# Will this change to a Trainium2 kernel pass its check?

The kernel runs 3 model parts in a row (loftr, citri, dsdec) on the 8 cores of one Trainium2 chip. It is written with Tile and Bass and kept as a source tree under src/, which a build step joins into one file. The check builds it, runs it in the instruction-level simulator with the race detector on, and compares the outputs with a reference. The source before the change passes.

## The change

~~~diff
--- a/src/citri/conv.py
+++ b/src/citri/conv.py
@@ -11,9 +11,9 @@
     x = k["xT_hi" if c > 1 else "xT_lo"][:, c % 2, :]
     wait(nc.tensor, *ready)
     return s.pe(chain(k, out, [(x[:, j:j + ROWS], diag(k, c)[:, j, :]) for j in range(TAPS)], shared=True))
-def normed(k, s, low, high):
+def normed(k, s):
     nc, stat = k.nc, k["cstat"]
-    root = norms.statistics(k, s, [k.bank(b) for b in BANKS], k["cstats"], stat[:, 0:2], EPS, [(low,), (high,)])
+    root = norms.statistics(k, s, [k.bank(b) for b in BANKS], k["cstats"], stat[:, 0:2], EPS)
     wait(nc.vector, root)
     shift = s.dve(nc.vector.tensor_scalar(stat[:, 2:3], stat[:, 0:1], stat[:, 1:2], -1.0, ALU.mult, ALU.mult))
     rows = [k["un"][:, 4 * i:4 * i + 4, :].rearrange("p c e -> p (c e)") for i in range(2)]
--- a/src/citri/plan.py
+++ b/src/citri/plan.py
@@ -16,8 +16,8 @@
         Slot("diag_a", (128, 2, TAPS, 256), BF16, "wa", 0, "taps", "conv"),
         Slot("diag_b", (128, 2, TAPS, 256), BF16, "diag", 0, "taps", "conv"),
         Slot("un", (128, CHUNKS, 128), BF16, w, 0, "conv", "conv"),
-        Slot("cstats", (128, 12), F32, w, 23040, "conv", "conv"),
-        Slot("cstat", (128, 3), F32, w, 23104, "conv", "conv"),
+        Slot("cstats", (128, 12), F32, w, 32320, "conv", "conv"),
+        Slot("cstat", (128, 3), F32, w, 32384, "conv", "conv"),
         Slot("hTc", (128, CHUNKS, 128), BF16, w, 2048, "conv", "up"),
         Slot("hidc", (128, HIDDEN, 2, ROWS + 1), BF16, w, 4096, "up", "own_gate"),
         Slot("hsum32", (128, 2 * HIDDEN), F32, c, 4192, "up", "up"),
--- a/src/citri/run.py
+++ b/src/citri/run.py
@@ -1,8 +1,18 @@
-from src.citri import mlp
+from src.citri import conv, mlp
 from src.common import warm
 from src.common.names import ACT
 from src.common.sync import Section
 from src.dsdec import cache
+def norm(k):
+    with Section(k, "citri_norm", pe="lat1 ident ones un perm w_up0 b0 b1 b2 b3 b4 b5", act="cstat un hTc vecs2 latT b1 b4 b5",
+                 dve="cstats cstat un hTc vecs2 b0 b3", pool="cstat half") as s:
+        for i, bank in ((2, 4), (3, 5)):
+            cache.piece(k, s, i, "act", (), bank)
+        warm.spin(k, 3, bank=2)
+        normed = conv.normed(k, s)
+        for mark in normed:
+            s.early(mark, "b6 b7")
+        s.pe(mlp.begin(k, conv.turned(k, s, *normed)))
 def hidden(k):
     k.rest = mlp.Rest(k)
     with Section(k, "citri_mlp", pe="hTc hTp hidc ysum w_sq w_up0 w_up1 w_down0 w_down1 lat2 ident b0 b1 b2 b3 b4 b5 b6 b7",
--- a/src/dsdec/load.py
+++ b/src/dsdec/load.py
@@ -20,6 +20,8 @@
     return by_heads(k, "w_uk") + whole(k, "w_kv", "dsdec_w_kv")
 def merge(k):
     return by_heads(k, "w_uv") + whole(k, "w_od", "dsdec_w_o")
+def ffn(k):
+    return halves(k, "w_gate", "dsdec_w_gate") + halves(k, "w_upd", "dsdec_w_up")
 def last(k):
     down, at, out = k.ins["dsdec_w_down"][:, :].rearrange("(r x) n -> x r n", r=8), 0, []
     for m, size in enumerate(PIECES):
--- a/src/loftr/run.py
+++ b/src/loftr/run.py
@@ -1,5 +1,4 @@
 from src.citri import conv, taps
-from src.citri import mlp as citri_mlp
 from src.common import vectors, warm
 from src.common.names import ACT
 from src.common.sync import Section
@@ -31,13 +30,12 @@
         warm.spin(k, 8, bank=4)
 def middle(k):
     with Section(k, "loftr_middle",
-                 pe="land_state ident sx qT mixa mixb mixT pick bias1 x2na x2nb h2T hidT xT_lo xT_hi un perm lat0 lat1 ones vec_rows2 "
-                    "w_up0 b0 b1 b2 b3",
-                 act="primed half sx mixT x2a x2b h2T hidT xT_hi edges cstat un hTc vecs2 latT b0 b1 b2 b3",
-                 dve="sx inv mixa mixb mixT stats statsb stat_a stat_b x2na x2nb h2T x2a x2b ident taps diag_a xT_lo edges "
-                     "cstats cstat un hTc vecs2 b0 b1 b2 b3",
-                 pool="stat_a stat_b cstat half xT_lo xT_hi x48s") as s:
+                 pe="ident sx qT mixa mixb mixT pick bias1 h2T hidT xT_lo xT_hi lat0 ones vec_rows2 b0 b1 b2 b3",
+                 act="primed half sx mixT h2T hidT xT_hi edges vecs2 latT b0 b1 b2 b3",
+                 dve="sx inv mixa mixb mixT stats statsb stat_a stat_b x2na x2nb h2T ident taps diag_a xT_lo edges vecs2 b0 b1 b2 b3",
+                 pool="stat_a stat_b half xT_lo xT_hi x48s") as s:
         state_in = state.run(k, s)
+        s.early(("pe", s.count["pe"]), "land_state")
         warm.prime(k, s, ACT.Gelu_apprx_tanh)
         warm.spin(k, 3, bank=6)
         mixed = mix.run(k, s, state_in, lambda: warm.spin(k, 5, bank=6))
@@ -46,9 +44,10 @@
             for i, bank in ((0, 4), (1, 3)):
                 cache.piece(k, s, i, "act", (), bank)
             later = vectors.turn(k, s, vectors.SECOND, "vec_rows2", "vecs2", 2)
-            warm.spin(k, 4, bank=6)
+            warm.spin(k, 2, bank=6)
             return later
         h2, x2 = attn_out.run(k, s, mixed, behind_output)
+        s.early(("pe", s.count["pe"]), "x2na x2nb")
         warm.spin(k, 2, bank=6)
         hidden = mlp.up(k, s, h2)
         diag = taps.by_dve(k, s, 0)
@@ -60,20 +59,11 @@
         turned, high = handover.run(k, s, 1, y["a", 1], y["b", 1])
         for half, ready in enumerate((low, high)):
             handover.kept(k, s, half, ready)
-        first = conv.convolve(k, s, 1)
-        s.early(first, "diag_a")
+        s.early(x2, "x2a x2b")
+        s.early(y["b", 1], "x2a x2b y0a y0b b4 b5 b7")
+        s.early(turned, "y0a y0b")
+        s.early(high, "b4 b5")
+        s.early(conv.convolve(k, s, 1), "diag_a b6")
         conv.convolve(k, s, 2, high)
-        last = conv.convolve(k, s, 3)
-        s.early(last, "diag_b b4 b5 b6 b7")
-        for i, bank in ((2, 3), (3, 5)):
-            cache.piece(k, s, i, "act", (), bank)
-        warm.spin(k, 3, bank=4)
-        normed = conv.normed(k, s, first, last)
-        for mark in (y["b", 1], high):
-            s.early(mark, "b4 b5")
-        for mark in normed:
-            s.early(mark, "b6 b7")
-        s.early(s.pe(citri_mlp.begin(k, conv.turned(k, s, *normed))), "b2")
-        for mark in (turned, y["b", 1]):
-            s.early(mark, "y0a y0b")
+        s.early(conv.convolve(k, s, 3), "diag_b b4 b5 b7")
 
--- a/src/outputs.py
+++ b/src/outputs.py
@@ -13,8 +13,8 @@
 def send_y1(k, sem):
     rows_to_first(k, sem, [(lambda r, odd=odd: k.rows1[r, odd::2, :], k["y1"][64 - 64 * odd:128 - 64 * odd, :]) for odd in range(2)],
                   [k.rows1])
-def store_y1(k):
-    for q in range(4):
+def store_y1(k, half):
+    for q in (2 * half, 2 * half + 1):
         store(k, k.outs[1][256 * q:256 * q + 256, :], k.rows1[2 * q:2 * q + 2])
 def store_y2(k):
     for half, engine in enumerate((k.nc.sync, k.nc.scalar)):
--- a/src/schedule.py
+++ b/src/schedule.py
@@ -60,11 +60,12 @@
     k.stream.group("tables", k.nc.sync, tables)
     k.stream.run("stream_citri", up + lat[1] + rest + lat[2] + dsdec_load.query(k))
     loftr.middle(k)
-    with_partner(k, 7, [(k["hTp"][:, c:c + 2, :], k["hTc"][:, c:c + 2, :]) for c in range(0, 8, 2)])
     from_first(k, 2, flat(k, "x48"), lambda r: flat(k, "x48s"))
     outputs.send_y0(k, 5)
+    citri.norm(k)
+    with_partner(k, 7, [(k["hTp"][:, c:c + 2, :], k["hTc"][:, c:c + 2, :]) for c in range(0, 8, 2)])
     k.stream.pause("hTc")
-    k.stream.run("stream_query", dsdec_load.keys(k) + lat[3] + lat[4] + lat[5] + dsdec_load.rotations(k) + dsdec_load.merge(k))
+    k.stream.run("stream_query", dsdec_load.keys(k) + lat[3] + lat[4] + lat[5] + dsdec_load.rotations(k))
     citri.hidden(k)
     gather(k, 1, k["land_sq"][:, :], k["msg_sq"][:, :], "R p f -> S (R p) f")
     from_pair(k, 3, lambda rank: k["land_kept"][:, rank, :], lambda rank, r: k["yk" if rank else "y48s"][:, r, :])
@@ -74,31 +75,33 @@
     follow(k, k.nc.gpsimd, "y48")
     with_partner(k, 6, [(k["land_yk"][:, :, :], k["yk"][:, :, :]), (k["land_yr"][:, :, :], k["yr"][:, :, :])], last=True)
     k.stream.pause("y48")
-    k.stream.run("stream_gate", dsdec_load.halves(k, "w_gate", "dsdec_w_gate"))
+    k.stream.run("stream_merge", dsdec_load.merge(k))
 def last_layer(k):
     dsdec.query(k)
     scatter(k, 0, k["land_q"][:, :, :], k["msg_q"][:, :, :])
     scatter(k, 1, k["land_k"][:, :, :], k["kvs"][:, :], "R (S j) f -> S j R f")
     dsdec.wait_for_queries(k)
     k.stream.pause("msg_q")
-    k.stream.run("stream_upd", dsdec_load.halves(k, "w_upd", "dsdec_w_up"))
+    k.stream.run("stream_ffn", dsdec_load.ffn(k))
+    outputs.store_y0(k)
     follow(k, k.nc.gpsimd, "land_q")
     outputs.send_y1(k, 7)
     dsdec.fill(k, "hidTd", "x2hi", "x2lo")
     dsdec.score(k)
     dsdec.attend(k)
     scatter(k, 2, k["land_c"][:, :, :], k["msg_c"][:, :, :])
+    k.stream.pause("msg_c")
+    outputs.store_y1(k, 0)
     dsdec.values(k)
     gather(k, 3, k["land_m"][:, :, :], flat(k, "mixTd"))
+    k.stream.pause("mixTd")
+    outputs.store_y1(k, 1)
     dsdec.out(k)
     gather(k, 4, k["land_x"][:, :, :], flat(k, "msg_x"))
     k.stream.pause("x2lo")
     k.stream.run("stream_last", dsdec_load.last(k))
-    outputs.store_y0(k)
     dsdec.ffn_up(k)
     gather(k, 5, k["land_h"][:, :, :], flat(k, "hidTd"))
-    k.stream.pause("hidTd")
-    outputs.store_y1(k)
     dsdec.ffn_down(k)
     gather(k, 6, k["land_y"][:, :, :], k["ys"][:, :], last=True)
     for engine in (k.nc.sync, k.nc.scalar):
~~~

## Review

The diff moves cstats and cstat in src/citri/plan.py from offsets 23040 and 23104 to 32320 and 32384. Which other slots does that file place in the same region, and from which section to which section do they live?

~~~text
$ cat -n src/citri/plan.py | sed -n '1,60p'
1	from src.citri.config import CHUNKS, HALF, HIDDEN, KEPT, ROWS, TAPS
2	from src.common.arena import Slot
3	from src.common.names import BF16, F32
4	def slots():
5	    w, c = "work", "const"
6	    halves = (128, HALF // 2, 138)
7	    out = [Slot(f"w_up{i}", (128, CHUNKS, 512), BF16, "cup", 8192 * i, "load", "up") for i in range(2)]
8	    out += [Slot(f"w_down{i}", (128, 4, 1024), BF16, "cdown", 8192 * i, "load", "own_gate") for i in range(2)]
9	    kept, rest = (128, CHUNKS, KEPT), (128, CHUNKS, ROWS - KEPT)
10	    out += [Slot(name, shape, BF16, "cdown", at, first, last) for name, shape, at, first, last in (
11	        ("hTp", (128, CHUNKS, ROWS), 16384, "load", "up"), ("yk", kept, 18432, "down", "own_gate"), ("yr", rest, 19200, "down", "own_gate"),
12	        ("land_yk", kept, 20480, "load", "own_gate"), ("land_yr", rest, 21248, "load", "own_gate"))]
13	    return out + [
14	        Slot("xT_lo", halves, BF16, w, 15712, "handover", "own_gate"),
15	        Slot("xT_hi", halves, BF16, w, 16288, "handover", "own_gate"),
16	        Slot("diag_a", (128, 2, TAPS, 256), BF16, "wa", 0, "taps", "conv"),
17	        Slot("diag_b", (128, 2, TAPS, 256), BF16, "diag", 0, "taps", "conv"),
18	        Slot("un", (128, CHUNKS, 128), BF16, w, 0, "conv", "conv"),
19	        Slot("cstats", (128, 12), F32, w, 23040, "conv", "conv"),
20	        Slot("cstat", (128, 3), F32, w, 23104, "conv", "conv"),
21	        Slot("hTc", (128, CHUNKS, 128), BF16, w, 2048, "conv", "up"),
22	        Slot("hidc", (128, HIDDEN, 2, ROWS + 1), BF16, w, 4096, "up", "own_gate"),
23	        Slot("hsum32", (128, 2 * HIDDEN), F32, c, 4192, "up", "up"),
24	        Slot("ysum", (128, CHUNKS, 2), BF16, c, 2752, "down", "down"),
25	        Slot("msg_sq", (2, 128), F32, w, 31616, "down", "down"),
26	        Slot("land_sq", (16, 128), F32, w, 30080, "load", "pool"),
27	        Slot("bias16", (128, CHUNKS), BF16, c, 7232, "up", "pool"),
28	        Slot("sq_bias", (128, 1), F32, c, 7264, "pool", "pool"),
29	        Slot("y1", (128, 1024), BF16, w, 10240, "citri_out", "y1_out"),
30	        Slot("squeezed", (128, 1), BF16, w, 12288, "pool", "pool"),
31	        Slot("yg", (128, CHUNKS, ROWS), BF16, w, 18944, "own_gate", "own_gate"),
32	        Slot("y48s", (128, CHUNKS, KEPT), BF16, w, 23552, "down", "own_gate"),
33	        Slot("x48s", (128, HALF, KEPT), BF16, w, 24320, "handover", "conv"),
34	        Slot("x48", (128, HALF, KEPT), BF16, w, 29696, "load", "kept"),
35	        Slot("y48", (128, CHUNKS, KEPT), BF16, w, 30720, "load", "kept"),
36	        Slot("my_y48", (128, KEPT), BF16, w, 31488, "pool", "kept"),
37	        Slot("land_kept", (128, 2, KEPT), BF16, w, 32128, "load", "kept"),
38	        Slot("half_ls", (128, CHUNKS), F32, c, 2784, "up", "pool"),
39	        Slot("gate", (128, CHUNKS), F32, w, 24704, "pool", "kept"),
40	        Slot("gls", (128, CHUNKS), F32, w, 24736, "pool", "own_gate"),
41	        Slot("w_sq", (128, CHUNKS, 128), BF16, "gate", 0, "load", "pool"),
42	        Slot("w_ex", (128, 1024), BF16, "gate", 2048, "load", "pool"),
43	    ]
~~~

The file places land_kept at 32128 in work, directly under the new cstats offset, with un at 0 and x48s at 24320 live to conv and hTc at 2048 live to up; KEPT was not shown. Which slots elsewhere lie near 32320, how large is work, and what are KEPT and the order of section names?

~~~text
$ grep -rnE '3[0-9]{4}|KEPT.*= *[0-9]|"conv"|work"[:,] *[0-9(]|"handover"|"taps"|Region|PHASES|STEPS' src
src/citri/config.py:5:KEPT = 48
src/citri/mlp.py:44:    out = [k.bank(b)[:, 0:HALF * 2 * (KEPT + 1)].rearrange("p (c b t) -> p c b t", c=HALF, b=2) for b in FIRST]
src/citri/mlp.py:48:            m = nc.tensor.matmul(out[c // HALF][:, c % HALF], block(k, i, c), k["hidc"][:, i, :, 0:KEPT + 1], start=i + c % HALF == 0,
src/citri/plan.py:14:        Slot("xT_lo", halves, BF16, w, 15712, "handover", "own_gate"),
src/citri/plan.py:15:        Slot("xT_hi", halves, BF16, w, 16288, "handover", "own_gate"),
src/citri/plan.py:16:        Slot("diag_a", (128, 2, TAPS, 256), BF16, "wa", 0, "taps", "conv"),
src/citri/plan.py:17:        Slot("diag_b", (128, 2, TAPS, 256), BF16, "diag", 0, "taps", "conv"),
src/citri/plan.py:18:        Slot("un", (128, CHUNKS, 128), BF16, w, 0, "conv", "conv"),
src/citri/plan.py:19:        Slot("cstats", (128, 12), F32, w, 23040, "conv", "conv"),
src/citri/plan.py:20:        Slot("cstat", (128, 3), F32, w, 23104, "conv", "conv"),
src/citri/plan.py:21:        Slot("hTc", (128, CHUNKS, 128), BF16, w, 2048, "conv", "up"),
src/citri/plan.py:25:        Slot("msg_sq", (2, 128), F32, w, 31616, "down", "down"),
src/citri/plan.py:26:        Slot("land_sq", (16, 128), F32, w, 30080, "load", "pool"),
src/citri/plan.py:33:        Slot("x48s", (128, HALF, KEPT), BF16, w, 24320, "handover", "conv"),
src/citri/plan.py:35:        Slot("y48", (128, CHUNKS, KEPT), BF16, w, 30720, "load", "kept"),
src/citri/plan.py:36:        Slot("my_y48", (128, KEPT), BF16, w, 31488, "pool", "kept"),
src/citri/plan.py:37:        Slot("land_kept", (128, 2, KEPT), BF16, w, 32128, "load", "kept"),
src/citri/taps.py:10:            taps = k["taps"][:, :].rearrange("p (j h c) -> p j h c", j=TAPS, h=2)[:, :, h, c:c + 1]
src/citri/taps.py:17:            m = k.nc.vector.tensor_scalar(diag(k, c)[:, j, 128 * h:128 * h + 128], k["ident"][:, :], k["taps"][:, tap:tap + 1],
src/schedule.py:15:ORDER = ["load", "norm_in", "keys", "cache", "query", "taps", "state", "mix", "attn_out", "mlp", "handover", "conv", "uk", "uk_out",
src/schedule.py:28:    k.stream.group("taps", nc.scalar, vectors.taps(k))
src/common/arena.py:6:    "work": 32 * KB,
src/common/vectors.py:18:        Slot("tap_rows", (128, 128), BF16, c, 3072, "load", "taps"),
src/common/vectors.py:21:        Slot("taps", (128, TAPS), F32, c, 3840, "load", "mlp"),
src/loftr/run.py:21:        s.early(vectors.turn(k, s, vectors.TAPS, "tap_rows", "taps", 7, early), "taps")
src/dsdec/plan.py:11:                                          ("w_upd", HID, "conv", "ffn_up")) for i in range(2)]
src/dsdec/plan.py:16:        Slot("w_kv", (128, CHUNKS, KV), BF16, "wa", 12288, "conv", "project"),
src/dsdec/plan.py:17:        Slot("w_uk", (128, LATC, OWN_HEADS, 128), BF16, "wa", 30720, "conv", "uk"),
src/dsdec/plan.py:18:        Slot("ukT", (128, OWN_HEADS, 512), BF16, "wa", 30720, "uk_out", "absorb"),
src/dsdec/plan.py:20:        Slot("w_uv", (128, LATC, OWN_HEADS, 128), BF16, "wa", 25856, "conv", "mix_d"),
~~~

KEPT is 48, so land_kept takes 32128 plus 2*48*2 bytes and ends at 32320; work is 32 KB, so both moved tiles fit above it, and the ORDER line starts at src/schedule.py:15. Slots with computed offsets stay open. How does schedule.py build the arena, and which calls surround the new citri.norm?

~~~text
$ cat -n src/schedule.py | sed -n '1,80p'
1	from src import outputs
2	from src.citri import load as citri_load
3	from src.citri import plan as citri_plan
4	from src.citri import run as citri
5	from src.citri import taps
6	from src.common import consts, vectors
7	from src.common.exchange import follow, from_first, from_pair, gather, open_links, scatter, with_partner
8	from src.common.stream import Stream
9	from src.dsdec import load as dsdec_load
10	from src.dsdec import plan as dsdec_plan
11	from src.dsdec import run as dsdec
12	from src.loftr import load as loftr_load
13	from src.loftr import plan as loftr_plan
14	from src.loftr import run as loftr
15	ORDER = ["load", "norm_in", "keys", "cache", "query", "taps", "state", "mix", "attn_out", "mlp", "handover", "conv", "uk", "uk_out",
16	         "up", "down", "pool", "kept", "project", "absorb", "own_gate", "fresh", "scores", "context", "citri_out", "y1_out",
17	         "mix_d", "merge", "ffn_up", "ffn_down", "end"]
18	def slots():
19	    return consts.slots() + vectors.slots() + loftr_plan.slots() + citri_plan.slots() + dsdec_plan.slots()
20	def loads(k):
21	    nc, table = k.nc, consts.tables(k.nc)
22	    consts.load_cast(k, table)
23	    k.rank = nc.partition_id()
24	    own, side = loftr_load.rows(k)
25	    k.stream.group("rows_own", nc.sync, own)
26	    k.stream.group("rows_side", nc.scalar, side)
27	    k.stream.group("vectors_early", nc.sync, vectors.rows(k, "vec_rows", vectors.EARLY))
28	    k.stream.group("taps", nc.scalar, vectors.taps(k))
29	    k.stream.group("bias_early", nc.scalar, vectors.bias_rows(k, "bias"))
30	    k.stream.group("bias_next", nc.scalar, vectors.bias_rows(k, "bias1"))
31	    k.stream.run("stream_loftr", loftr_load.weights(k, "w_k", "w_v", "w_q", "w_o"))
32	    k.stream.group("vectors_late", nc.sync, vectors.rows(k, "vec_rows2", vectors.LATE)
33	                   + vectors.bias_rows(k, "bias2"))
34	    loftr_load.fills(k)
35	    consts.permutation(k)
36	    return consts.rest(k, table) + dsdec_load.constants(k)
37	def run(k):
38	    with k.tc.manual_schedule():
39	        k.stream = Stream(k)
40	        outputs.landings(k)
41	        landings = [k[n][:] for n in ("land_state", "land_sq", "x48", "land_kept", "y48", "hTp", "land_yk", "land_yr")] + [k.rows0, k.tail0]
42	        with open_links(k, landings, 8) as k.links:
43	            first_layers(k)
44	        landings = [k[n][:] for n in ("land_q", "land_k", "land_c", "land_m", "land_x", "land_h", "land_y")]
45	        with open_links(k, landings + [k.rows1], 8) as k.links:
46	            last_layer(k)
47	def flat(k, name):
48	    return k[name][:, :, :].rearrange("p c t -> p (c t)")
49	def first_layers(k):
50	    tables = loads(k)
51	    loftr.front(k)
52	    taps.by_pool(k, 2)
53	    gather(k, 0, k["land_state"][:, :, :], k["part"][:, :])
54	    taps.by_pool(k, 3)
55	    loftr.queries(k)
56	    taps.by_pool(k, 1)
57	    k.stream.pause("part")
58	    lat, (up, rest) = dsdec_load.cache(k), citri_load.weights(k)
59	    k.stream.run("stream_mlp", lat[0] + loftr_load.weights(k, "w_mup", "w_mdown"))
60	    k.stream.group("tables", k.nc.sync, tables)
61	    k.stream.run("stream_citri", up + lat[1] + rest + lat[2] + dsdec_load.query(k))
62	    loftr.middle(k)
63	    with_partner(k, 7, [(k["hTp"][:, c:c + 2, :], k["hTc"][:, c:c + 2, :]) for c in range(0, 8, 2)])
64	    from_first(k, 2, flat(k, "x48"), lambda r: flat(k, "x48s"))
65	    outputs.send_y0(k, 5)
66	    k.stream.pause("hTc")
67	    k.stream.run("stream_query", dsdec_load.keys(k) + lat[3] + lat[4] + lat[5] + dsdec_load.rotations(k) + dsdec_load.merge(k))
68	    citri.hidden(k)
69	    gather(k, 1, k["land_sq"][:, :], k["msg_sq"][:, :], "R p f -> S (R p) f")
70	    from_pair(k, 3, lambda rank: k["land_kept"][:, rank, :], lambda rank, r: k["yk" if rank else "y48s"][:, r, :])
71	    dsdec.fill(k, "hT1", "sqT", "q32", "p32")
72	    dsdec.beside_sums(k)
73	    gather(k, 4, k["y48"][:, :, :], k["my_y48"][:, :])
74	    follow(k, k.nc.gpsimd, "y48")
75	    with_partner(k, 6, [(k["land_yk"][:, :, :], k["yk"][:, :, :]), (k["land_yr"][:, :, :], k["yr"][:, :, :])], last=True)
76	    k.stream.pause("y48")
77	    k.stream.run("stream_gate", dsdec_load.halves(k, "w_gate", "dsdec_w_gate"))
78	def last_layer(k):
79	    dsdec.query(k)
80	    scatter(k, 0, k["land_q"][:, :, :], k["msg_q"][:, :, :])
~~~

The new section citri_norm in src/citri/run.py uses Section from src.common.sync and calls s.early with a list of tiles. What do Section and early do: which marks does a tile carry after a section, and which engine waits at its start?

~~~text
$ cat -n src/common/sync.py | sed -n '1,70p'
1	ENGINES = ("pe", "act", "dve", "pool")
2	def lines(tc):
3	    return {e: tc.alloc_semaphore(f"line_{e}") for e in ENGINES}
4	class Section:
5	    def __init__(self, k, name, **uses):
6	        self.k, self.uses, self.done = k, uses, {}
7	        self.count, self.marks = dict.fromkeys(ENGINES, 0), 0
8	        self.guard = k.tc.tile_critical(name=name, done=self.done)
9	    def __enter__(self):
10	        self.guard.__enter__()
11	        return self
12	    def __exit__(self, *error):
13	        if error[0] is None:
14	            for e, names in self.uses.items():
15	                assert self.count[e], f"{e} has no mark"
16	                self.early((self.k.lines[e], self.count[e]), names)
17	            assert all(e in self.uses for e in ENGINES if self.count[e]), "an engine's tensors are not listed"
18	        return self.guard.__exit__(*error)
19	    def early(self, mark, names):
20	        mark = (self.k.lines.get(mark[0], mark[0]), mark[1]) if isinstance(mark[0], str) else mark
21	        self.done.setdefault(mark, []).extend(self.k[n][:] for n in names.split())
22	    def _mark(self, engine, inst):
23	        self.marks += 1
24	        inst.then_inc(self.k.lines[engine], self.marks - self.count[engine])
25	        self.count[engine] = self.marks
26	        return self.k.lines[engine], self.marks
27	    def pe(self, inst):
28	        return self._mark("pe", inst)
29	    def act(self, inst):
30	        return self._mark("act", inst)
31	    def dve(self, inst):
32	        return self._mark("dve", inst)
33	    def pool(self, inst):
34	        return self._mark("pool", inst)
35	def wait(engine, *marks):
36	    for sem, count in marks:
37	        engine.wait_ge(sem, count)
~~~

schedule.py shows citri.norm will stand after two transfers, from_first of x48s and outputs.send_y0, ahead of with_partner on hTc; sync.py shows Section counts marks from zero and hands a done table to tile_critical. How does the library use done, enter waits, and reset the line semaphores?

~~~text
$ grep -rnE 'tile_critical|[^a-z]done[^a-z]' lib/concourse
(library or docs, not printed)
~~~

The grep pointed to tile_critical with its done table at lib/concourse/tile_rust.pyi lines 849 to 854. Those lines did not yet show the rules. What does done promise for a listed tile, what about tiles unlisted, and are the semaphores cleared between two sections?

~~~text
$ cat -n lib/concourse/tile_rust.pyi | sed -n '847,926p'
(library or docs, not printed)
~~~

Those stub lines gave only the signature of tile_critical, so the rules of done stay open. The diff drops the arguments low and high that carried marks into conv.normed. What does src/citri/conv.py read and write, in which banks, and with which waits between engines in convolve, normed and turned?

~~~text
$ cat -n src/citri/conv.py | sed -n '1,50p'
1	from src.citri.config import EPS, ROWS, TAPS, chunk
2	from src.citri.taps import diag
3	from src.common import norms, turn
4	from src.common.matmul import chain
5	from src.common.names import ACT, ALU
6	from src.common.sync import wait
7	from src.common.vectors import of
8	BANKS, TURNED = (6, 7), (0, 1, 3)
9	def convolve(k, s, c, *ready):
10	    nc, out = k.nc, k.bank(BANKS[c // 2])[:, 256 * (c % 2):256 * (c % 2) + 256]
11	    x = k["xT_hi" if c > 1 else "xT_lo"][:, c % 2, :]
12	    wait(nc.tensor, *ready)
13	    return s.pe(chain(k, out, [(x[:, j:j + ROWS], diag(k, c)[:, j, :]) for j in range(TAPS)], shared=True))
14	def normed(k, s, low, high):
15	    nc, stat = k.nc, k["cstat"]
16	    root = norms.statistics(k, s, [k.bank(b) for b in BANKS], k["cstats"], stat[:, 0:2], EPS, [(low,), (high,)])
17	    wait(nc.vector, root)
18	    shift = s.dve(nc.vector.tensor_scalar(stat[:, 2:3], stat[:, 0:1], stat[:, 1:2], -1.0, ALU.mult, ALU.mult))
19	    rows = [k["un"][:, 4 * i:4 * i + 4, :].rearrange("p c e -> p (c e)") for i in range(2)]
20	    a = norms.centre(k, s, rows[0], k.bank(BANKS[0]), stat)
21	    wait(nc.scalar, shift)
22	    b = s.act(nc.scalar.activation(rows[1], k.bank(BANKS[1]), ACT.Identity, bias=stat[:, 2:3], scale=stat[:, 1:2]))
23	    return a, b
24	def turned(k, s, *ready):
25	    nc, done = k.nc, {}
26	    places = [(TURNED[0], q) for q in range(4)] + [(TURNED[1], q) for q in range(3)] + [(TURNED[2], 0)]
27	    for bank, ready_q, engine in ((TURNED[0], ready[0], nc.vector), (TURNED[1], ready[1], nc.scalar), (TURNED[2], (), nc.vector)):
28	        wait(nc.tensor, *([ready_q] if ready_q else ()))
29	        mine = [n for n, (b, _) in enumerate(places) if b == bank]
30	        for n in mine:
31	            out = k.bank(bank)[:, 128 * places[n][1]:128 * places[n][1] + 128]
32	            m = nc.tensor.matmul(out, k["un"][:, n, :], k["perm"][:, :], start=True, stop=True)
33	        wait(engine, s.pe(m))
34	        affine = turn.affine_act if engine is nc.scalar else turn.affine_dve
35	        for n in mine:
36	            i, at = chunk(n), 128 * places[n][1]
37	            done[n] = i, affine(k, s, k["hTc"][:, i, :], k.bank(bank)[:, at:at + 128], of(k, "citri_g_a0", i), of(k, "citri_b_a0", i))
38	    return [done[n] for n in (0, 4, 1, 5, 2, 6, 3, 7)]
~~~

conv.py shows statistics reading banks 6 and 7, turned writing banks 0, 1 and 3, and hTc leaving through affine marks; the diff now hands banks 4 to 7 to a second section by early marks. In src/loftr/run.py, which engine's marks are x2, y, turned and high, and where are these banks used?

~~~text
$ cat -n src/loftr/run.py | sed -n '28,82p'
28	                 dve="vecs b_q1 qm qe qT b2 b3") as s:
29	        query.run(k, s)
30	        attn_out.start(k)
31	        warm.spin(k, 8, bank=4)
32	def middle(k):
33	    with Section(k, "loftr_middle",
34	                 pe="land_state ident sx qT mixa mixb mixT pick bias1 x2na x2nb h2T hidT xT_lo xT_hi un perm lat0 lat1 ones vec_rows2 "
35	                    "w_up0 b0 b1 b2 b3",
36	                 act="primed half sx mixT x2a x2b h2T hidT xT_hi edges cstat un hTc vecs2 latT b0 b1 b2 b3",
37	                 dve="sx inv mixa mixb mixT stats statsb stat_a stat_b x2na x2nb h2T x2a x2b ident taps diag_a xT_lo edges "
38	                     "cstats cstat un hTc vecs2 b0 b1 b2 b3",
39	                 pool="stat_a stat_b cstat half xT_lo xT_hi x48s") as s:
40	        state_in = state.run(k, s)
41	        warm.prime(k, s, ACT.Gelu_apprx_tanh)
42	        warm.spin(k, 3, bank=6)
43	        mixed = mix.run(k, s, state_in, lambda: warm.spin(k, 5, bank=6))
44	        def behind_output():
45	            warm.spin(k, 1, bank=6)
46	            for i, bank in ((0, 4), (1, 3)):
47	                cache.piece(k, s, i, "act", (), bank)
48	            later = vectors.turn(k, s, vectors.SECOND, "vec_rows2", "vecs2", 2)
49	            warm.spin(k, 4, bank=6)
50	            return later
51	        h2, x2 = attn_out.run(k, s, mixed, behind_output)
52	        warm.spin(k, 2, bank=6)
53	        hidden = mlp.up(k, s, h2)
54	        diag = taps.by_dve(k, s, 0)
55	        y = {("a", 0): mlp.down(k, s, "a", 0, hidden), ("b", 0): mlp.down(k, s, "b", 0, ready=[x2]), ("a", 1): mlp.down(k, s, "a", 1)}
56	        _, low = handover.run(k, s, 0, y["a", 0], y["b", 0])
57	        y["b", 1] = mlp.down(k, s, "b", 1)
58	        s.early(("pe", s.count["pe"]), "w_o w_mup w_mdown")
59	        conv.convolve(k, s, 0, low, diag)
60	        turned, high = handover.run(k, s, 1, y["a", 1], y["b", 1])
61	        for half, ready in enumerate((low, high)):
62	            handover.kept(k, s, half, ready)
63	        first = conv.convolve(k, s, 1)
64	        s.early(first, "diag_a")
65	        conv.convolve(k, s, 2, high)
66	        last = conv.convolve(k, s, 3)
67	        s.early(last, "diag_b b4 b5 b6 b7")
68	        for i, bank in ((2, 3), (3, 5)):
69	            cache.piece(k, s, i, "act", (), bank)
70	        warm.spin(k, 3, bank=4)
71	        normed = conv.normed(k, s, first, last)
72	        for mark in (y["b", 1], high):
73	            s.early(mark, "b4 b5")
74	        for mark in normed:
75	            s.early(mark, "b6 b7")
76	        s.early(s.pe(citri_mlp.begin(k, conv.turned(k, s, *normed))), "b2")
77	        for mark in (turned, y["b", 1]):
78	            s.early(mark, "y0a y0b")
~~~

loftr/run.py shows y from mlp.down, x2 from attn_out.run and high from handover.run, but not their engines. Now x2a and x2b are released by x2 and y b 1 alone. Which lines read or write x2a, x2b, y0a, y0b and x2na, which engines, and what defaults has norms.statistics?

~~~text
$ grep -rnE '"x2|x2\[|x2a|x2b|"y0|y0a|def statistics|def down|def begin|"land_state"|s\.(dve|act|pool)\(.*x2|for (x|e|m|q) in ready|for .* in zip\(.*ready|def piece|"x2n' src
src/citri/mlp.py:12:def begin(k, ready):
src/outputs.py:4:    shapes = (("y0_rows", 128, 512), ("y0_tail", 32, 512), ("y1_rows", 128, 1024))
src/outputs.py:9:    rows_to_first(k, sem, [(lambda r: k.rows0[r], k["y0a"][:, :]), (lambda r: k.tail0[r], k["y0b"][0:32, :])], [k.rows0, k.tail0])
src/schedule.py:41:        landings = [k[n][:] for n in ("land_state", "land_sq", "x48", "land_kept", "y48", "hTp", "land_yk", "land_yr")] + [k.rows0, k.tail0]
src/schedule.py:53:    gather(k, 0, k["land_state"][:, :, :], k["part"][:, :])
src/schedule.py:87:    dsdec.fill(k, "hidTd", "x2hi", "x2lo")
src/schedule.py:95:    k.stream.pause("x2lo")
src/common/stream.py:4:def pieces(slot, out, source):
src/common/norms.py:3:def statistics(k, s, pieces, stats, out, eps, ready=()):
src/loftr/handover.py:12:        nc.tensor.transpose(ps[:, c, 0:ROWS], k["y0a"][:, cols], k["ident"][:, :])
src/loftr/handover.py:13:        m = nc.tensor.transpose(ps[:, c, ROWS:ROWS + SIDE], k["y0b"][0:SIDE, cols], k["ident"][0:SIDE, 0:SIDE])
src/loftr/mlp.py:22:def down(k, s, t, half, hidden=(), ready=()):
src/loftr/mlp.py:31:    return s.dve(nc.vector.tensor_tensor(k["y0" + t][0:rows, cols], out, k["x2" + t][0:rows, cols], ALU.add))
src/loftr/state.py:9:    m = s.pe(chain(k, out, [(k["ident"][:, :], k["land_state"][:, r, :]) for r in range(CORES)]))
src/loftr/plan.py:14:        Slot("land_state", (128, 8, LAND), BF16, w, 7392, "load", "state"),
src/loftr/plan.py:21:        Slot("x2a", (128, 512), F32, w, 19136, "attn_out", "mlp"),
src/loftr/plan.py:22:        Slot("x2b", (128, 512), F32, w, 21184, "attn_out", "mlp"),
src/loftr/plan.py:37:        Slot("x2na", (128, 512), BF16, w, 2048, "attn_out", "attn_out"),
src/loftr/plan.py:38:        Slot("x2nb", (128, 512), BF16, w, 3072, "attn_out", "attn_out"),
src/loftr/plan.py:41:        Slot("y0a", (128, 512), BF16, w, 13600, "mlp", "pool"),
src/loftr/plan.py:42:        Slot("y0b", (128, 512), BF16, w, 14656, "mlp", "pool"),
src/loftr/run.py:36:                 act="primed half sx mixT x2a x2b h2T hidT xT_hi edges cstat un hTc vecs2 latT b0 b1 b2 b3",
src/loftr/run.py:37:                 dve="sx inv mixa mixb mixT stats statsb stat_a stat_b x2na x2nb h2T x2a x2b ident taps diag_a xT_lo edges "
src/loftr/run.py:78:            s.early(mark, "y0a y0b")
src/loftr/attn_out.py:23:    a, b = norm_in.normed(k, s, k.bank(BANKS["a"]), k.bank(BANKS["b"])[0:SIDE, :], k["x2na"][:, :], k["x2nb"][0:SIDE, :],
src/loftr/attn_out.py:28:    h2 = norm_in.turned(k, s, k["x2na"], k["x2nb"], k["h2T"], "loftr_g_m", "loftr_b_m", (0, 1), a, b)
src/loftr/attn_out.py:33:        m = s.act(nc.scalar.copy(k["x2" + t][0:rows, :], k.bank(BANKS[t])[0:rows, :]))
src/dsdec/absorb.py:9:        s.pool(k.nc.gpsimd.memset(k[name][:, :, TOKENS:PAD] if name in ("hT1", "sqT", "x2hi", "x2lo") else k[name][:], 0.0))
src/dsdec/merge.py:29:    full = s.dve(v.tensor_tensor(k["x2f"][:, :, :], out, k["xsel"][:, :, :], ALU.add))
src/dsdec/merge.py:31:    s.dve(v.tensor_copy(k["x2hi"][:, :, 0:TOKENS], k["msg_x"][:, :, :]))
src/dsdec/merge.py:33:    s.dve(v.tensor_tensor(k["x2lo"][:, :, 0:TOKENS], k["x2f"][:, :, :], k["msg_x"][:, :, :], ALU.subtract))
src/dsdec/plan.py:49:        Slot("x2f", (128, 2, TOKENS), F32, d, 14528, "merge", "merge"),
src/dsdec/plan.py:50:        Slot("x2hi", (128, 2, PAD), BF16, d, 14912, "fresh", "ffn_down"),
src/dsdec/plan.py:51:        Slot("x2lo", (128, 2, PAD), BF16, d, 15168, "fresh", "ffn_down"),
src/dsdec/ffn.py:58:    for term in ("x2hi", "x2lo"):
src/dsdec/ffn.py:61:                               start=term == "x2hi", stop=False, skip_group_check=True)
src/dsdec/ffn.py:62:def down(k, s):
src/dsdec/cache.py:24:def piece(k, s, i, engine, last=(), bank=None):
~~~

loftr/mlp.py:31 shows one vector add per down call reading x2 and writing y0, so y b 1 follows the earlier vector adds; norms.py:3 shows ready defaults to an empty tuple; x2na and x2nb lie under hTc. In src/citri/mlp.py, which banks and marks does begin use, and what continues them?

~~~text
$ cat -n src/citri/mlp.py | sed -n '1,60p'
1	from src.citri.config import CHUNKS, HALF, HIDDEN, KEPT, ROWS
2	from src.common.matmul import chain
3	from src.common.names import ACT, ALU, AX
4	from src.common.sync import wait
5	from src.common.vectors import add_bias_turned, of
6	UP = (2, 3, 4, 5)
7	FIRST, SUMS, REST = (6, 7), 0, (2, 4)
8	OWN, PARTNER = 0, 1
9	def constants(k, s):
10	    s.dve(k.nc.vector.tensor_scalar(k["half_ls"][:, :], of(k, "citri_ls0", 0, CHUNKS), 0.5, None, ALU.mult))
11	    s.dve(k.nc.vector.tensor_copy(k["bias16"][:, :], of(k, "citri_b_down0", 0, CHUNKS)))
12	def begin(k, ready):
13	    out = k.bank(UP[0])
14	    for n, (c, mark) in enumerate(ready):
15	        wait(k.nc.tensor, mark)
16	        for q in range(4):
17	            m = k.nc.tensor.matmul(out[:, ROWS * q:ROWS * q + ROWS], k["w_up0"][:, c, 128 * q:128 * q + 128], k["hTc"][:, c, :],
18	                                   start=n + q == 0, stop=n == CHUNKS - 1, skip_group_check=True)
19	    return m
20	def up(k, s, who, begun=False):
21	    nc, v, marks, x = k.nc, k.nc.vector, [], k["hTp" if who else "hTc"]
22	    for group in range(2):
23	        out = k.bank(UP[2 * who + group])
24	        for q in range(4 if group or not begun else 0):
25	            m = chain(k, out[:, ROWS * q:ROWS * q + ROWS], [(k[f"w_up{group}"][:, c, 128 * q:128 * q + 128], x[:, c, :])
26	                                                            for c in range(CHUNKS)], shared=True)
27	        if group or not begun:
28	            wait(nc.scalar, s.pe(m))
29	        for pair in range(2):
30	            for q in (2 * pair, 2 * pair + 1):
31	                i = 4 * group + q
32	                m = s.act(nc.scalar.activation(k["hidc"][:, i, who, 1:], out[:, ROWS * q:ROWS * q + ROWS], ACT.Gelu_apprx_tanh,
33	                                               bias=of(k, "citri_b_up0", i)))
34	            part, sums = slice(i - 1, i + 1), k["hsum32"][:, HIDDEN * who + i - 1:HIDDEN * who + i + 1]
35	            wait(v, m)
36	            m = s.dve(v.tensor_reduce(sums, k["hidc"][:, part, who, 1:], AX.X, ALU.add))
37	            wait(v, m)
38	            marks.append(s.dve(v.tensor_copy(k["hidc"][:, part, who, 0:1], sums.unsqueeze(2))))
39	    return marks
40	def block(k, i, c):
41	    return k[f"w_down{i // 4}"][:, i % 4, 128 * c:128 * c + 128]
42	def first(k, s, own, partner):
43	    nc, v, sq = k.nc, k.nc.vector, k.bank(SUMS)[0:2, 0:128]
44	    out = [k.bank(b)[:, 0:HALF * 2 * (KEPT + 1)].rearrange("p (c b t) -> p c b t", c=HALF, b=2) for b in FIRST]
45	    for i in range(HIDDEN):
46	        wait(nc.tensor, *((own[i // 2], partner[i // 2]) if i % 2 == 0 else ()))
47	        for c in range(CHUNKS):
48	            m = nc.tensor.matmul(out[c // HALF][:, c % HALF], block(k, i, c), k["hidc"][:, i, :, 0:KEPT + 1], start=i + c % HALF == 0,
49	                                 stop=i == HIDDEN - 1, skip_group_check=True)
50	    wait(v, s.pe(m))
51	    sums = [s.dve(v.tensor_copy(k["ysum"][:, HALF * n:HALF * n + HALF, :], out[n][:, :, :, 0])) for n in range(2)]
52	    wait(nc.tensor, sums[1])
53	    squeezed = s.pe(chain(k, sq, [(k["ysum"][:, c, :], k["w_sq"][:, c, :]) for c in range(CHUNKS)]))
54	    y48 = yk = ()
55	    for n in (1, 0):
56	        own_part, part = slice(HALF * n, HALF * n + HALF), slice(HALF * (1 - n), HALF * (1 - n) + HALF)
57	        bias = of(k, "citri_b_down0", HALF * n, HALF).unsqueeze(2).to_broadcast([128, HALF, KEPT])
58	        wait(nc.scalar, y48 or sums[0])
59	        wait(v, *([yk] if yk else []))
60	        y48 = s.dve(v.tensor_tensor(k["y48s"][:, own_part, :], out[n][:, :, OWN, 1:], bias, ALU.add))
~~~

mlp.py shows begin waits on each hTc mark on the tensor engine and fills bank 2, where the new spin also writes on that engine first. Still open: how the end of loftr_middle orders entry of citri_norm. What do docs/ say of done, entry waits and clearing in tile_critical?

~~~text
$ grep -rnE '`?done=|tile_critical.*(wait|engine|enter|clear|semaphore|done|body|tile)|critical body|body.*(cleared|zeroed|semaphore)' docs
(library or docs, not printed)
~~~

The grep pointed to lines 140 to 180 of docs/trainium-docs/programming-models/02-tile.md: counts start at each section's entry, so sections may share a semaphore. What else do those lines require of values, left-out tensors and entry waits that the split and the early releases could break?

~~~text
$ cat -n docs/trainium-docs/programming-models/02-tile.md | sed -n '135,181p'
(library or docs, not printed)
~~~

The last lines show that with done= body instructions get waits for earlier work on their tensors, and that section counts start at entry. Not read: inside statistics and cache.piece, handover's engines, stream.pause and the exchange bodies. Does the changed kernel pass with these points weighed as open?

## Verdict

1. The change moves normalization, hTc and begin into citri_norm, releases tiles earlier, moves cstats and cstat, and delays loads while reordering transfers and stores.
2. Memory: land_kept ends at 32128 + 2*48*2 = 32320 (plan.py:37). cstats ends at 32320 + 12*4 = 32368, and cstat at 32384 + 3*4 = 32396, inside 32 KB. The old cstat at 23104 lay under x2b, which ends at 21184 + 512*4 = 23232.
3. Waits: normed loses the marks first and last. The diff lists them for b6 and b7, and 02-tile.md:153 gives body instructions of a section with done= waits for earlier work on their tensors. Inside the section, root, shift and the turned waits remain (conv.py:17-33).
4. Counts: Section restarts at zero (sync.py:7), and values count from entry (02-tile.md:147,157), so sharing line semaphores is allowed. No middle mark enters normed.
5. Early releases: the vector adds at loftr/mlp.py:31 read x2, so y b 1 covers the earlier ones. convolve 2 waits for high (conv.py:12), ahead of the last mark, which releases b4, b5 and b7.
6. Bank 2 receives the spin and then begin on the tensor engine; the section's closing mark releases it.
7. Open: the bodies of statistics, piece and handover, and the queue order of moved loads, transfers and stores. A deadlock there weighs most. The printed call order shows no cycle, so passing is likely.

Forecast: passes.

## The check

~~~text
tile_stack_loftr_citri_dsdec.py: 49 modules, 1862 lines
Relative error of output 0 in the simulator: 2.714e-03
Relative error of output 1 in the simulator: 3.296e-03
Relative error of output 2 in the simulator: 4.654e-03
1 passed
~~~

## What the pass rests on

The changed kernel passed with errors below 5e-3, so the diff's done marks now stand in for the two waits that normed lost. How does norms.statistics read each bank, does an empty ready leave it with no wait on the tensor engine, and does any tensor engine wait come first?

~~~text
$ cat -n src/common/norms.py | sed -n '1,40p'
1	from src.common.names import ALU
2	from src.common.sync import wait
3	def statistics(k, s, pieces, stats, out, eps, ready=()):
4	    v, rows = k.nc.vector, out.shape[0]
5	    for i, piece in enumerate(pieces):
6	        wait(v, *(ready[i] if ready else ()))
7	        m = s.dve(v.bn_stats(stats[:, 6 * i:6 * i + 6], piece))
8	    wait(v, m)
9	    m = s.dve(v.bn_aggr(out, stats[:, 0:6 * len(pieces)]))
10	    wait(v, m)
11	    m = s.dve(v.tensor_scalar(out[:, 1:2], out[:, 1:2], eps, None, ALU.add))
12	    return root(k, s, out[:, 1:2], out[:, 1:2], k["half"][0:rows, 0:1], m)
13	def root(k, s, out, x, half, *ready):
14	    wait(k.nc.gpsimd, *ready)
15	    return s.pool(k.nc.gpsimd.tensor_tensor(out, x, half, ALU.pow))
16	def centre(k, s, out, x, stat, *ready):
17	    wait(k.nc.vector, *ready)
18	    return s.dve(k.nc.vector.tensor_scalar(out, x, stat[:, 0:1], stat[:, 1:2], ALU.subtract, ALU.mult))
~~~

norms.py:5-7 shows one bn_stats per bank, with no wait in the body when ready is empty, so the second bn_stats, which reads bank 7, rests on Tile's wait for the listed mark. How are the banks and the work slots allocated, as separate named tensors or pool tiles?

~~~text
$ grep -rnE 'def bank|alloc_psum|alloc_sbuf|"b\{|f"b|psum|def __getitem__' src
src/citri/mlp.py:74:            names |= {f"w_down{i // 4}", f"b{REST[half]}"} | ({"pick", "bias2"} if i == 0 and who == OWN else set())
src/common/arena.py:54:        nc.alloc_sbuf_tensor("arena", [128, total], mybir.dt.uint8)
src/common/arena.py:57:        self.tensors = {s.name: nc.alloc_sbuf_tensor_at(s.name, list(s.shape), s.dtype, offset=low + base[s.region] + s.at)
src/common/arena.py:59:        self.banks = [nc.alloc_psum_tensor(f"bank{i}", [128, 512], F32) for i in range(BANKS)]
src/common/arena.py:60:    def __getitem__(self, name):
src/common/kernel.py:10:    def __getitem__(self, name):
src/common/kernel.py:14:    def bank(self, i):
src/common/kernel.py:17:    def bank16(self, i):
~~~

arena.py:59 shows each bank as its own PSUM tensor, so listing b6 under a mark does not list b7. With b7 removed from the last convolution's mark alone, does the read of bank 7 in citri_norm still find an order behind convolutions 2 and 3?

The mark of convolution 3 listed for b7 makes bn_stats in citri_norm wait until convolutions 2 and 3 have filled bank 7. It replaces the mark last that normed formerly awaited inside one section. Without it, b7 is finished at y b 1 alone, a vector mark of mlp.down taken before convolution 2. The vector engine then waits for bank 6 but not for convolutions 2 and 3, so the race detector should report a write and a read of bank 7 with nothing ordering them.

~~~diff
--- a/src/loftr/run.py
+++ b/src/loftr/run.py
@@ -65,5 +65,5 @@
         s.early(high, "b4 b5")
         s.early(conv.convolve(k, s, 1), "diag_a b6")
         conv.convolve(k, s, 2, high)
-        s.early(conv.convolve(k, s, 3), "diag_b b4 b5 b7")
+        s.early(conv.convolve(k, s, 3), "diag_b b4 b5")
 
~~~

The build succeeds and the simulator stops with a RaceCondition on bank7, between a matmul of convolution 2 or 3 on the tensor engine and the second bn_stats on the vector engine.

~~~text
tile_stack_loftr_citri_dsdec.py: 49 modules, 1862 lines
E   concourse.bass_interp.WorkerRaceCondition: Worker process crashed during simulation: 1 (exit code 1), 2 (exit code 1), 3 (exit code 1), 4 (exit code 1), 5 (exit code 1), 6 (exit code 1), 7 (exit code 1), 8 (exit code 1)
E   Worker 1 raised bass_rust.PsumBankConflict: PSUM bank conflict (core 0): DVE READ(bank7) and the earlier PE WRITE(bank7) both use PSUM bank 7, partitions 0-31, and nothing orders them: the earlier instruction is PE instruction #302 and engine DVE is only synchronized with PE instructions through #291. Two engines may not access one 2048-byte PSUM bank within the same 32-partition quadrant at the same time, reads included and whether or not their bytes overlap (here partitions 0-127 on PE and 0-127 on DVE): the bank is one single-ported RAM per partition and the hardware does not arbitrate. On trn2 the NEFF runs to completion and NRT reports TRAINIUM_NC_ERROR_TYPE_PSUM_COLLISION (NRT_EXEC_COMPLETED_WITH_ERR, code 1004), a colliding read can return corrupted data and a colliding Activation or DVE write is mostly dropped; measured for every pairing of a PE write, an Activation read or write and a DVE read or write in one block, clean across quadrants and across banks. Order the two with a semaphore wait, or put them on different banks. (neuron-cc's scheduler fences such pairs, in a 
E   Prior Instruction I-1026 :  PE Matmult out=[dt.float32@bank7_set:[[512, 128], [1, 256]]] in=[dt.bfloat16@timed_kernel/diag_b_167_set+2560:[[5632, 128], [1, 256]], dt.bfloat16@timed_kernel/xT_hi_165_set+10:[[276, 128], [1, 128]]] start_tensor_calc=False stop_tensor_calc=True tile_size=(128, 128) tile_position=(0, 0)  update:S[line_pe]++1 layer=timed_kernel
E   Current Instruction I-3253 : DVE BNStats out=[dt.float32@timed_kernel/cstats_169_set+6:[[12, 128], [1, 6]]] in=[dt.float32@bank7_set:[[512, 128], [1, 512]]]  update:S[line_dve]++1 layer=timed_kernel
E   Prior WRITE AP: PhysicalAccessPattern(ap=[[512, 128], [1, 256]], offset=0, dtype=dt.float32, dynamic_ap_info=None, memref='bank7', memsetref='bank7_set', shape_register=None, bass_ap=None)
E   Current READ AP: PhysicalAccessPattern(ap=[[512, 128], [1, 512]], offset=0, dtype=dt.float32, dynamic_ap_info=None, memref='bank7', memsetref='bank7_set', shape_register=None, bass_ap=None)
E   Prior Instruction Traceback:
E     File "test_sim_stack_loftr_citri_dsdec.py", line 1161, in test_tile_stack_loftr_citri_dsdec
E       _rtest()
E     File "test_sim_stack_loftr_citri_dsdec.py", line 867, in test_tile_stack_loftr_citri_dsdec
E       _ret = tile_stack_loftr_citri_dsdec_kernel(tc, ins, outs)
E     File "src/main.py:21, in tile_stack_loftr_citri_dsdec_kernel
E       schedule__run(common_kernel__Kernel(tc, ins, outs, schedule__slots(), schedule__ORDER))
E     File "src/schedule.py:43, in schedule__run
E       schedule__first_layers(k)
E     File "src/schedule.py:62, in schedule__first_layers
E       loftr_run__middle(k)
E     File "src/loftr/run.py:67, in loftr_run__middle
E       citri_conv__convolve(k, s, 2, high)
E     File "src/citri/conv.py:13, in citri_conv__convolve
E       return s.pe(common_matmul__chain(k, out, [(x[:, j:j + citri_config__ROWS], citri_taps__diag(k, c)[:, j, :]) for j in range(citri_config__TAPS)], shared=True))
E     File "src/common/matmul.py:3, in common_matmul__chain
E       m = k.nc.tensor.matmul(out, a, b, start=start and n == 0, stop=stop and n == len(terms) - 1, skip_group_check=shared)
E   Current Instruction Traceback:
E     File "test_sim_stack_loftr_citri_dsdec.py", line 1161, in test_tile_stack_loftr_citri_dsdec
E       _rtest()
E     File "test_sim_stack_loftr_citri_dsdec.py", line 867, in test_tile_stack_loftr_citri_dsdec
E       _ret = tile_stack_loftr_citri_dsdec_kernel(tc, ins, outs)
E     File "src/main.py:21, in tile_stack_loftr_citri_dsdec_kernel
E       schedule__run(common_kernel__Kernel(tc, ins, outs, schedule__slots(), schedule__ORDER))
E     File "src/schedule.py:43, in schedule__run
E       schedule__first_layers(k)
E     File "src/schedule.py:65, in schedule__first_layers
E       citri_run__norm(k)
E     File "src/citri/run.py:12, in citri_run__norm
E       normed = citri_conv__normed(k, s)
E     File "src/citri/conv.py:16, in citri_conv__normed
E       root = common_norms__statistics(k, s, [k.bank(b) for b in citri_conv__BANKS], k["cstats"], stat[:, 0:2], citri_config__EPS)
E     File "src/common/norms.py:7, in common_norms__statistics
E       m = s.dve(v.bn_stats(stats[:, 6 * i:6 * i + 6], piece))
E   (The other workers' errors are in this exception's `raised`, and on stderr.)
1 failed
~~~

## Why

In src/loftr/run.py the changed loftr_middle lists b7 under convolution 3's mark on line_pe. That mark puts the second bn_stats of citri_norm (src/common/norms.py:7) behind the convolutions that fill bank 7. With b7 taken off that mark alone, b7 stayed listed only at y b 1, a vector mark, and the run failed: the bn_stats read of bank7 was unordered with PE instruction #302, a matmul of convolution 2. The bank and the pair were as the try foresaw; worker 1 raised PsumBankConflict, where the try had named RaceCondition. The runs do not isolate the other early releases, the moved cstats and cstat, or the reordered loads, transfers and stores. In these versions the statistics of bank 7 held with convolution 3's mark awaited inside normed or listed for b7, and failed with neither.

Read before the verdict: src/citri/plan.py:1-60, src/schedule.py:1-80, src/common/sync.py:1-70, lib/concourse/tile_rust.pyi:847-926, src/citri/conv.py:1-50, src/loftr/run.py:28-82, src/citri/mlp.py:1-60, docs/trainium-docs/programming-models/02-tile.md:135-181.
